# Will this change to a Trainium2 kernel pass its check?

The kernel runs 3 model parts in a row (sdxl, openelm, qwen317) on the 8 cores of one Trainium2 chip. It is written with Tile and Bass and kept as a source tree under src/, which a build step joins into one file. The check builds it, runs it in the instruction-level simulator with the race detector on, and compares the outputs with a reference. The source before the change passes.

## The change

~~~diff
--- a/src/schedule.py
+++ b/src/schedule.py
@@ -3,7 +3,7 @@
 from src.common.stream import Stream
 from src.openelm import attn as e_attn, ffn as e_ffn, hand_over, loads as e_loads, plan as e_plan, qkv as e_qkv, tables
 from src.qwen317 import ffn as q_ffn, intake as q_intake, loads as q_loads, plan as q_plan
-from src.sdxl import attn, cross_kv, ffn, loads as s_loads, plan as s_plan, qkv, rows
+from src.sdxl import attn, ffn, loads as s_loads, plan as s_plan, qkv, rows
 STEPS = ["setup", "s_self", "s_ckv", "s_mix", "s_oproj", "s_cq", "s_rows", "s_ag", "s_ffn", "s_rs", "e_in", "e_kv", "e_attn", "e_ag", "e_ffn", "e_rs",
          "q_in", "q_ag", "q_ffn", "q_rs", "q_sum", "end"]
 def plan(k):
@@ -25,7 +25,6 @@
         setup.load(k)
         attn.run(k)
         attn.exchange(k)
-        cross_kv.run(k)
         stream.go("wco", "gate", "up", hold=["opR", "ckR", "cvR"])
         rows.run(k)
         ffn.gather(k)
--- a/src/sdxl/attn.py
+++ b/src/sdxl/attn.py
@@ -38,7 +38,15 @@
         for kt in range(4):
             inst = s.pe.eng.transpose(pt[:, kt, 128 * j:128 * j + 128], t["P"][:, u % 4, 128 * kt:128 * kt + 128], t["ident"][:, :])
         self.turned[u] = s.pe.did(inst)
-        if j:
+        if hd == 4:
+            lane, cols = (s.act, s.dve)[j], slice(128 * j, 128 * j + 128)
+            n = lane.take(s.pe, self.turned[u], t["PT"][:, 0, :, cols], pt[:, :, cols])
+            s.ready(lane, n, s.k.pair[1])
+            if j:
+                self.put[hd] = lane, n
+            else:
+                s.pe.wait(lane, n)
+        elif j:
             lane = s.dve if hd % 2 else s.act
             if hd >= 2:
                 lane.wait(s.pe, self.mixed)
@@ -68,6 +76,7 @@
             if slots[-1] == 2:
                 lane = (s.dve, s.act)[(n + m) % 2]
                 used[lane.name] = lane, lane.take(s.pe, s.pe.did(inst), t[f"opS{m}"][:, a:a + width], ps[:, 0:width])
+                s.ready(*used[lane.name], s.k.pair[t.uses["attn"][f"out{m}"][n] // 2])
         for lane, n in used.values():
             s.ready(lane, n, t[f"opS{m}"])
 def run(k):
@@ -82,25 +91,27 @@
             heads.scores(u)
             if u < 4:
                 warm(s, 1 + u % 2, "attn")
-            source.go(0 if u < 4 else 2 if u == 6 else 4)
+            source.go((0, 0, 0, 0, 3, 3, 2, 3, 3, 2)[u])
             heads.normalize(u - 1)
             heads.turn(u - 2)
             if u == 6:
                 heads.mix(0)
         heads.normalize(9)
         put = source.take()
+        warm(s, 3, "attn")
         heads.turn(8)
         heads.mix(1)
         heads.turn(9)
-        s.pe.wait(s.act, max(put, heads.exp[9], heads.mixes[1]))
-        heads.project(0, (0, 1))
+        s.pe.wait(s.act, max(put, heads.exp[9]))
+        heads.project(0, (0,))
         heads.mix(2)
-        heads.project(1, (0, 1))
+        s.ready(s.act, heads.mixes[2], k.pair[2])
+        heads.project(0, (1,))
         heads.project(0, (2,))
-        heads.project(1, (2,))
+        heads.project(1, (0, 1, 2))
         s.finished(s.pe, "qT", "kTo", "kTr", "vo", "vr", "P", "PT", "ident", "mixS", "s_wo", "memT", "s_wckv")
-        s.finished(s.act, "P", "PT", "mixS", "st2", *k.pair)
-        s.finished(s.dve, "P", "PT", "st2", *k.pair)
+        s.finished(s.act, "P", "PT", "mixS", "st2")
+        s.finished(s.dve, "P", "PT", "st2")
 def exchange(k):
     t = k.t
     send_groups(k, [(sums_to_owners(t["opR"], [t["opS0"], t["opS1"]], 2), [t["opR"][:]]), cross_kv.sends(k)])
--- a/src/sdxl/cross_kv.py
+++ b/src/sdxl/cross_kv.py
@@ -1,17 +1,14 @@
 from src.common.arena import BF16
-from src.common.fold import add_row, halves
-from src.common.order import section
 from src.sdxl.config import CKV, KT_MEM
 RUN = 4
 def turn(s, half):
     t, n = s.k.t, KT_MEM // 2
-    ps = t.bank("ln1", "mem", half).bitcast(BF16).rearrange("p (k n) -> p k n", k=n)
+    ps = t.bank("qkv", "mem", half).bitcast(BF16).rearrange("p (k n) -> p k n", k=n)
     for i in range(n):
         g, j = divmod(n * half + i, RUN)
         first = 128 * RUN * g + j
         inst = s.pe.eng.transpose(ps[:, i, :], t["mem"][:, first:128 * RUN * (g + 1):RUN], t["ident"][:, :])
-    m = s.pe.did(inst)
-    return lambda: s.act.take(s.pe, m, t["memT"][:, n * half:n * half + n, :], ps)
+    s.act.take(s.pe, s.pe.did(inst), t["memT"][:, n * half:n * half + n, :], ps)
 class Products:
     def __init__(self, s):
         self.s, self.i = s, 0
@@ -27,17 +24,6 @@
         n = self.s.act.take(self.s.pe, self.made, self.s.k.t["ckvS"][:, :], self.ps)
         self.s.ready(self.s.act, n, self.s.k.t["ckvS"])
         return n
-def spread(s, i, pair):
-    n, lane = add_row(s, pair, s.k.t["rows6"][:, 2 + i, :], alone=True), (s.dve, s.act)[i % 2]
-    return lane, lane.take(s.pe, n, halves(s.k.t["norm4"][:, i, :]), pair[:, :, 0:320])
-def run(k):
-    t = k.t
-    with section(k, "spread_rows") as s:
-        for i in range(4):
-            spread(s, i, t.pair_of("cross_kv", "rows", i))
-        s.finished(s.pe, "rows6", "lanes2")
-        s.finished(s.act, "norm4", *k.pair)
-        s.finished(s.dve, "norm4", *k.pair)
 def sends(k):
     t = k.t
     return [(t[dst][:], t["ckvS"][:, CKV * i:CKV * i + CKV], "repeat", "R p f -> S p R f", {}) for i, dst in enumerate(("ckR", "cvR"))], [t["ckR"][:], t["cvR"][:]]
--- a/src/sdxl/ln1.py
+++ b/src/sdxl/ln1.py
@@ -2,7 +2,6 @@
 from src.common.consts import turn_vectors, vec
 from src.common.kernel import Act, Alu
 from src.common.warm import warm
-from src.sdxl import cross_kv
 from src.sdxl.config import EPS
 def stats(s, x, st, bn):
     dve = s.dve
@@ -40,13 +39,9 @@
     t, st, dve = s.k.t, s.k.t["st1"], s.dve
     s.act.eng.preload_act_table_set("natural_log_exp_and_others")
     copy = turn_vectors(s, 0, t.bank("ln1", "vectors"))
-    warm(s, 5, "ln1")
-    put_mem = cross_kv.turn(s, 0)
-    found = []
-    for j in range(2):
-        found.append(rstd(s, st[:, 4 * j:4 * j + 4], stats(s, t[f"x{j}"], st[:, 4 * j:4 * j + 4], st[:, 8 + 24 * j:32 + 24 * j].rearrange("p (a b) -> p a b", b=6))))
-        if j == 0:
-            put_mem()
+    warm(s, 10, "ln1")
+    found = [rstd(s, st[:, 4 * j:4 * j + 4], stats(s, t[f"x{j}"], st[:, 4 * j:4 * j + 4], st[:, 8 + 24 * j:32 + 24 * j].rearrange("p (a b) -> p a b", b=6)))
+             for j in range(2)]
     normed = []
     for j in range(2):
         dve.wait(s.act, found[j])
@@ -55,7 +50,5 @@
     copied = copy()
     dve.wait(dve, copied)
     s.act.wait(dve, copied)
-    ready = turn(s, normed)
-    cross_kv.turn(s, 1)()
-    return ready
+    return turn(s, normed)
 
--- a/src/sdxl/loads.py
+++ b/src/sdxl/loads.py
@@ -8,10 +8,10 @@
     out = {"x": []}
     for j in range(2):
         out["x"].append((t[f"x{j}"], t[f"x{j}"][:, :], x[bass.ds(half * 256 + 128 * j, 128), :]))
-    out["x"] += [(t["mem"], t["mem"][:, a:a + 1024], ins["sdxl_mem"][:, a:a + 1024]) for a in (0, 1024)]
     out["qkv"] = [(t["s_w" + n], t["s_w" + n][:].rearrange("p (g j) n -> p g j n", j=2), runs(ins["sdxl_w_" + n], 5, 2)) for n in "kvq"]
-    out["ckv"] = [(t["s_wckv"], t["s_wckv"][:, i].rearrange("p (g j) n -> p g j n", j=RUN), runs(ins[n], KT_MEM // RUN, RUN))
-                  for i, n in enumerate(("sdxl_w_ck", "sdxl_w_cv"))]
+    out["ckv"] = [(t["mem"], t["mem"][:], ins["sdxl_mem"][:, :])]
+    out["ckv"] += [(t["s_wckv"], t["s_wckv"][:, i].rearrange("p (g j) n -> p g j n", j=RUN), runs(ins[n], KT_MEM // RUN, RUN))
+                   for i, n in enumerate(("sdxl_w_ck", "sdxl_w_cv"))]
     wo, dst = ins["sdxl_w_o"], t["s_wo"]
     out["wo"] = [(dst, dst[:, 0:2, :], tiles(wo[0:256, :])), (dst, dst[0:64, 2, :], wo[256:320, :])]
     for n in ("cq", "co"):
--- a/src/sdxl/plan.py
+++ b/src/sdxl/plan.py
@@ -1,11 +1,11 @@
 from src.common.arena import F32, BF16
 BANKS = {
-    "ln1": [("turned", (0, 1, 2), ()), ("vectors", (7,), ()), ("spare", (6,), ()), ("mem", (5, 3), ())],
-    "qkv": [("spare", (6,), ()), ("k", (4, 5, 6), ("spare",)), ("v", (7, 0), ()), ("q", (1, 2, 3), ())],
+    "ln1": [("turned", (0, 1, 2), ()), ("vectors", (7,), ()), ("spare", (6,), ())],
+    "qkv": [("spare", (6,), ()), ("k", (4, 5, 6), ("spare",)), ("v", (7, 0), ()), ("q", (1, 2, 3), ()), ("mem", (4, 5), ("k",))],
     "attn": [("scores", (0, 1), ()), ("turned", (2, 3), ()), ("mixed", (4, 5, 4), ()), ("spare", (7,), ()), ("product", (6,), ()),
              ("out0", (0, 1, 7), ("scores", "spare")), ("out1", (3, 5, 6), ("turned", "mixed", "product"))],
-    "cross_kv": [("rows", tuple(range(8)), ())],
-    "rows": [("sums", (0, 1), ()), ("small", (2,), ()), ("turned", (3,), ()), ("vectors", (7,), ()), ("spare", (6,), ())],
+    "rows": [("sums", (0, 1), ()), ("spread", (2, 3, 4, 5, 6, 7, 2, 3), ()), ("vectors", (4,), ("spread",)), ("small", (2,), ("spread",)),
+             ("turned", (3,), ("spread",)), ("spare", (6,), ("spread",))],
     "cross": [("keys_turned", (7, 6), ()), ("queries", (4, 5), ()), ("queries_turned", (6,), ("keys_turned",)), ("scores", (0, 1, 2), ()),
               ("turned", (0, 1, 2), ("scores",)), ("spare", (3,), ()), ("mixed", (6, 7), ("queries_turned", "keys_turned")), ("next", (4, 5), ("queries",))],
     "ffn": [("spare", (7,), ()), ("ring", tuple(range(8)), ("spare",))],
@@ -28,7 +28,7 @@
     ("resid", 133376, [128, 640], F32, "s_oproj", "end"),
     ("rows6", 166912, [2, 6, 640], BF16, "setup", "s_rows"),
     ("row_down", 135936, [2, 640], BF16, "setup", "e_in"),
-    ("norm4", 161792, [128, 4, 640], BF16, "s_ckv", "s_rows"),
+    ("norm4", 161792, [128, 4, 640], BF16, "s_rows", "s_rows"),
     ("xg", 199680, [128, 640], F32, "s_rows", "s_rows"),
     ("opR", 37120, [64, 8, 640], BF16, "s_self", "s_oproj"),
     ("ckR", 141312, [128, 8, 160], BF16, "s_self", "s_rows"),
--- a/src/sdxl/qkv.py
+++ b/src/sdxl/qkv.py
@@ -2,7 +2,7 @@
 from src.common.matmul import accumulate
 from src.common.order import section
 from src.common.warm import warm
-from src.sdxl import ln1
+from src.sdxl import cross_kv, ln1
 from src.sdxl.config import HALF, HEADS, SCALE, SLOTS
 def run(k):
     t = k.t
@@ -11,7 +11,6 @@
         s.finished(pool, "kTo")
         pool.did(pool.eng.memset(t["kTo"][64:128, 2, :], 0.0))
         ready = ln1.run(s)
-        mem_put = act.n
         warm(s, 2, "qkv")
         hT = lambda kk: t["hT"][:, kk, :]
         def project(what, i, m, n, lhs, rhs, lane, out, scale=None):
@@ -22,15 +21,20 @@
             project("k", i, m, HALF, lambda kk: t["s_wk"][:, kk, cols], hT, (act, dve)[i % 2], t["kTo"][0:m, i, :])
         s.ready(act, act.n, t["kTo"])
         s.ready(dve, dve.n, t["kTo"])
+        keys = act.n, dve.n
         for j in range(2):
             project("v", j, 128, 64 * HEADS, lambda kk: t["hT"][:, kk, 128 * j:128 * j + 128], lambda kk: t["s_wv"][:, kk, :],
                     (dve, act)[j], t["vo"][:, j, :])
         s.ready(act, act.n, t["vo"])
         s.ready(dve, dve.n, t["vo"])
-        s.pe.wait(act, mem_put)
         for i, m in enumerate(SLOTS):
+            if i == 2:
+                s.pe.wait(act, keys[0])
+                s.pe.wait(dve, keys[1])
+                cross_kv.turn(s, 0)
             cols = slice(128 * i, 128 * i + m)
             project("q", i, m, HALF, lambda kk: t["s_wq"][:, kk, cols], hT, (dve, act)[i % 2], t["qT"][0:m, i, :], SCALE)
+        cross_kv.turn(s, 1)
         s.finished(s.pe, "s_wq", "s_wk", "s_wv", "hT", "xn0", "xn1", "ident", "vstage0", "mem")
         s.finished(act, "qT", "hT", "st1", "vecs0", "epsc", "memT", *k.pair)
         s.finished(dve, "qT", "hT", "st1", "vecs0", "x0", "x1", "xn0", "xn1", *k.pair)
--- a/src/sdxl/rows.py
+++ b/src/sdxl/rows.py
@@ -1,5 +1,5 @@
 from src.common.consts import turn_vectors
-from src.common.fold import halves, layer_norm, project, start_from, turn
+from src.common.fold import add_row, halves, layer_norm, project, start_from, turn
 from src.common.order import section
 from src.common.warm import warm
 from src.sdxl import cross
@@ -10,6 +10,18 @@
     t = s.k.t
     n = layer_norm(s, sums, n, t["norm4"][:, 2 * i, :], t["norm4"][:, 2 * i + 1, :], t["xg"], xn, t["stl"], t.bank("rows", "small"), "rows", EPS)
     return turn(s, xn, n, out, t.bank("rows", "turned")), keep(s, sums)
+def spread(s):
+    t, put = s.k.t, []
+    for i in range(4):
+        pair, lane = t.pair_of("rows", "spread", i), (s.dve, s.act)[i % 2]
+        if i == 3:
+            s.pe.wait(*put[0])
+        n = add_row(s, pair, t["rows6"][:, 2 + i, :], alone=True)
+        put.append((lane, lane.take(s.pe, n, halves(t["norm4"][:, i, :]), pair[:, :, 0:320])))
+    s.pe.wait(*put[1])
+    copied = turn_vectors(s, 1, t.bank("rows", "vectors"))()
+    s.pe.wait(*put[3])
+    return copied
 def add_partial(s, pair):
     t, counts = s.k.t, []
     for b in range(2):
@@ -23,10 +35,11 @@
 def run(k):
     t = k.t
     with section(k, "rows") as s:
-        copied = turn_vectors(s, 1, t.bank("rows", "vectors"))()
         sums = t.pair_of("rows", "sums")
+        start_from(s, sums, t["xr"], t["ident"], t["rows6"][:, 0, :])
+        copied = spread(s)
+        s.pe.wait(s.dve, copied)
         warm(s, 6, "rows")
-        start_from(s, sums, t["xr"], t["ident"], t["rows6"][:, 0, :])
         n = add_partial(s, sums)
         n, kept = norm(s, sums, n, 0, t["c_xn"], t["h2T"])
         cross.turn_keys(s, copied)
~~~

## Review

The diff reorders src/sdxl/attn.py most heavily: unit pair hd == 4 now copies PT in halves, a wait on mixes[1] is dropped and pair[1], pair[2] are marked ready early. Which waits guard the PT slots, the mixed banks and the out banks in the source before the change?

~~~text
$ cat -n src/sdxl/attn.py | sed -n '1,80p'
1	from src.common.arena import BF16
2	from src.common.consts import make_pairs
3	from src.common.exchange import send_groups, sums_to_owners
4	from src.common.order import section
5	from src.common.softmax import divide, exponentials, minus_max
6	from src.common.warm import warm
7	from src.sdxl import cross_kv
8	from src.sdxl.config import SLOTS
9	class Heads:
10	    def __init__(self, s):
11	        self.s = s
12	        self.exp, self.norm, self.turned, self.put, self.mixes = {}, {}, {}, {}, {}
13	    def cols(self, u):
14	        st = self.s.k.t["st2"]
15	        return st[:, 3 * u:3 * u + 1], st[:, 3 * u + 1:3 * u + 2], st[:, 3 * u + 2:3 * u + 3]
16	    def scores(self, u):
17	        s, t = self.s, self.s.k.t
18	        hd, j = u // 2, u % 2
19	        i, rows = hd // 2, slice(64 * (hd % 2), 64 * (hd % 2) + 64)
20	        ps, (nmax, tot, _) = t.bank("attn", "scores", u % 2), self.cols(u)
21	        if u > 1:
22	            s.pe.wait(s.act, self.exp[u - 2])
23	        for half, keys in enumerate((t["kTo"], t["kTr"])):
24	            inst = s.pe.eng.matmul(ps[:, 256 * half:256 * half + 256], t["qT"][rows, i, 128 * j:128 * j + 128], keys[rows, i, :], start=True, stop=True)
25	        n = minus_max(s, s.pe.did(inst), ps, nmax)
26	        if u >= 4:
27	            s.act.wait(s.pe, self.turned[u - 4])
28	        self.exp[u] = exponentials(s, n, [ps], [t["P"][:, u % 4, :]], nmax, tot)
29	    def normalize(self, u):
30	        _, tot, inv = self.cols(u)
31	        self.norm[u] = divide(self.s, self.exp[u], [self.s.k.t["P"][:, u % 4, :]], tot, inv)
32	    def turn(self, u):
33	        s, t, hd, j = self.s, self.s.k.t, u // 2, u % 2
34	        pt = t.bank("attn", "turned", hd % 2).bitcast(BF16).rearrange("p (k n) -> p k n", k=4)
35	        s.pe.wait(s.dve, self.norm[u])
36	        if hd >= 2:
37	            s.pe.wait(*self.put[hd - 2])
38	        for kt in range(4):
39	            inst = s.pe.eng.transpose(pt[:, kt, 128 * j:128 * j + 128], t["P"][:, u % 4, 128 * kt:128 * kt + 128], t["ident"][:, :])
40	        self.turned[u] = s.pe.did(inst)
41	        if j:
42	            lane = s.dve if hd % 2 else s.act
43	            if hd >= 2:
44	                lane.wait(s.pe, self.mixed)
45	            self.put[hd] = lane, lane.take(s.pe, self.turned[u], t["PT"][:, hd % 2], pt)
46	    def mix(self, i):
47	        s, t, m = self.s, self.s.k.t, SLOTS[i]
48	        heads = range(2 * i, 2 * i + m // 64)
49	        for hd in heads:
50	            s.pe.wait(*self.put[hd])
51	        mp = t.bank("attn", "mixed", i)[:, 0:256]
52	        for kt in range(4):
53	            v = (t["vo"], t["vr"])[kt // 2][:, kt % 2, :]
54	            for hd in heads:
55	                p = 64 * (hd % 2)
56	                inst = s.pe.eng.matmul(mp[p:p + 64, :], v[:, 64 * hd:64 * hd + 64], t["PT"][:, hd % 2, kt, :], start=kt == 0, stop=kt == 3)
57	        self.mixed = s.pe.did(inst)
58	        order = lambda ap, axes: ap.rearrange(f"p ({axes}) -> p r m t", r=8, m=2)
59	        self.mixes[i] = s.act.take(s.pe, self.mixed, order(t["mixS"][0:m, i, :], "m r t"), order(mp[0:m, :], "r m t"))
60	    def project(self, m, slots):
61	        s, t, used = self.s, self.s.k.t, {}
62	        for n, ps in enumerate(t.banks("attn", f"out{m}")):
63	            a, width = 512 * n, min(512, 1280 - 512 * n)
64	            for i in slots:
65	                s.pe.wait(s.act, self.mixes[i])
66	                rows = SLOTS[i]
67	                inst = s.pe.eng.matmul(ps[:, 0:width], t["mixS"][0:rows, i, 128 * m:128 * m + 128], t["s_wo"][0:rows, i, a:a + width], start=i == 0, stop=i == 2)
68	            if slots[-1] == 2:
69	                lane = (s.dve, s.act)[(n + m) % 2]
70	                used[lane.name] = lane, lane.take(s.pe, s.pe.did(inst), t[f"opS{m}"][:, a:a + width], ps[:, 0:width])
71	        for lane, n in used.values():
72	            s.ready(lane, n, t[f"opS{m}"])
73	def run(k):
74	    with section(k, "attn") as s:
75	        make_pairs(s)
76	        heads, source = Heads(s), cross_kv.Products(s)
77	        heads.scores(0)
78	        heads.scores(1)
79	        warm(s, 8, "attn")
80	        heads.normalize(0)
~~~

The lines showed that line 56 of attn.py reads PT at hd % 2, so mix(1) reads half 0 for head 2, and old line 45 copies only at j = 1, behind line 44 for hd >= 2. The new branch copies head 4 into half 0 at j = 0. Lines 81 on: does mix(1) come before or after turn(8)?

~~~text
$ cat -n src/sdxl/attn.py | sed -n '73,125p'
73	def run(k):
74	    with section(k, "attn") as s:
75	        make_pairs(s)
76	        heads, source = Heads(s), cross_kv.Products(s)
77	        heads.scores(0)
78	        heads.scores(1)
79	        warm(s, 8, "attn")
80	        heads.normalize(0)
81	        for u in range(2, 10):
82	            heads.scores(u)
83	            if u < 4:
84	                warm(s, 1 + u % 2, "attn")
85	            source.go(0 if u < 4 else 2 if u == 6 else 4)
86	            heads.normalize(u - 1)
87	            heads.turn(u - 2)
88	            if u == 6:
89	                heads.mix(0)
90	        heads.normalize(9)
91	        put = source.take()
92	        heads.turn(8)
93	        heads.mix(1)
94	        heads.turn(9)
95	        s.pe.wait(s.act, max(put, heads.exp[9], heads.mixes[1]))
96	        heads.project(0, (0, 1))
97	        heads.mix(2)
98	        heads.project(1, (0, 1))
99	        heads.project(0, (2,))
100	        heads.project(1, (2,))
101	        s.finished(s.pe, "qT", "kTo", "kTr", "vo", "vr", "P", "PT", "ident", "mixS", "s_wo", "memT", "s_wckv")
102	        s.finished(s.act, "P", "PT", "mixS", "st2", *k.pair)
103	        s.finished(s.dve, "P", "PT", "st2", *k.pair)
104	def exchange(k):
105	    t = k.t
106	    send_groups(k, [(sums_to_owners(t["opR"], [t["opS0"], t["opS1"]], 2), [t["opR"][:]]), cross_kv.sends(k)])
~~~

mix(1) at line 93 follows turn(8) at line 92, so the new early copy of head 4 puts bytes in PT half 0 before head 2 is mixed. Hazards: (a) that overwrite, (b) bank 6 product and source.take, (c) bank releases of pair, (d) mem, norm4 placement, (e) rows banks. What shape and life has PT, and which tiles lie beside norm4 and mem?

~~~text
$ cat -n src/sdxl/plan.py | sed -n '1,75p'
1	from src.common.arena import F32, BF16
2	BANKS = {
3	    "ln1": [("turned", (0, 1, 2), ()), ("vectors", (7,), ()), ("spare", (6,), ()), ("mem", (5, 3), ())],
4	    "qkv": [("spare", (6,), ()), ("k", (4, 5, 6), ("spare",)), ("v", (7, 0), ()), ("q", (1, 2, 3), ())],
5	    "attn": [("scores", (0, 1), ()), ("turned", (2, 3), ()), ("mixed", (4, 5, 4), ()), ("spare", (7,), ()), ("product", (6,), ()),
6	             ("out0", (0, 1, 7), ("scores", "spare")), ("out1", (3, 5, 6), ("turned", "mixed", "product"))],
7	    "cross_kv": [("rows", tuple(range(8)), ())],
8	    "rows": [("sums", (0, 1), ()), ("small", (2,), ()), ("turned", (3,), ()), ("vectors", (7,), ()), ("spare", (6,), ())],
9	    "cross": [("keys_turned", (7, 6), ()), ("queries", (4, 5), ()), ("queries_turned", (6,), ("keys_turned",)), ("scores", (0, 1, 2), ()),
10	              ("turned", (0, 1, 2), ("scores",)), ("spare", (3,), ()), ("mixed", (6, 7), ("queries_turned", "keys_turned")), ("next", (4, 5), ("queries",))],
11	    "ffn": [("spare", (7,), ()), ("ring", tuple(range(8)), ("spare",))],
12	    "sum": [("sums", (6, 7), ()), ("spare", (4,), ())],
13	}
14	REGIONS = [
15	    ("s_wq", 0, [128, 10, 320], BF16, "setup", "s_self"),
16	    ("s_wk", 6400, [128, 10, 320], BF16, "setup", "s_self"),
17	    ("s_wv", 12800, [128, 10, 320], BF16, "setup", "s_self"),
18	    ("s_wckv", 19200, [128, 2, 16, 160], BF16, "setup", "s_self"),
19	    ("s_wo", 29440, [128, 3, 1280], BF16, "setup", "s_self"),
20	    *((f"opS{m}", 47360 + 2560 * m, [128, 1280], BF16, "s_self", "s_mix") for m in range(2)),
21	    ("s_wcq", 60160, [128, 10, 1280], BF16, "setup", "s_cq"),
22	    ("s_wco", 85760, [128, 10, 1280], BF16, "setup", "s_rows"),
23	    ("s_wg", 0, [128, 10, 640], BF16, "s_mix", "s_ffn"),
24	    ("s_wu", 12800, [128, 10, 640], BF16, "s_mix", "s_ffn"),
25	    ("s_wdn", 111360, [128, 5, 1280], BF16, "s_mix", "s_ffn"),
26	    ("permS", 130304, [128, 128], BF16, "setup", "e_in"),
27	    ("stl", 132352, [128, 20], F32, "s_rows", "s_rows"),
28	    ("resid", 133376, [128, 640], F32, "s_oproj", "end"),
29	    ("rows6", 166912, [2, 6, 640], BF16, "setup", "s_rows"),
30	    ("row_down", 135936, [2, 640], BF16, "setup", "e_in"),
31	    ("norm4", 161792, [128, 4, 640], BF16, "s_ckv", "s_rows"),
32	    ("xg", 199680, [128, 640], F32, "s_rows", "s_rows"),
33	    ("opR", 37120, [64, 8, 640], BF16, "s_self", "s_oproj"),
34	    ("ckR", 141312, [128, 8, 160], BF16, "s_self", "s_rows"),
35	    ("cvR", 143872, [128, 8, 160], BF16, "s_self", "s_rows"),
36	    ("h3Ra", 146432, [128, 8, 320], BF16, "s_ag", "s_ffn"),
37	    ("h3Rb", 151552, [128, 8, 320], BF16, "s_ag", "s_ffn"),
38	    ("rsR", 156672, [128, 8, 640], BF16, "s_rs", "e_in"),
39	    ("y0R", 166912, [128, 8, 640], BF16, "s_ffn", "end"),
40	    *((f"x{j}", 156672 + 2560 * j, [128, 1280], BF16, "setup", "s_self") for j in range(2)),
41	    *((f"xn{j}", 161792 + 2560 * j, [128, 1280], BF16, "s_self", "s_self") for j in range(2)),
42	    ("st1", 132608, [128, 64], F32, "s_self", "s_self"),
43	    ("st2", 132864, [128, 30], F32, "s_self", "s_self"),
44	    ("hT", 177152, [128, 10, 256], BF16, "s_self", "s_self"),
45	    ("qT", 187392, [128, 3, 256], BF16, "s_self", "s_self"),
46	    ("kTo", 188928, [128, 3, 256], BF16, "s_self", "s_self"),
47	    ("kTr", 190464, [128, 3, 256], BF16, "s_self", "s_self"),
48	    ("vo", 192000, [128, 2, 320], BF16, "s_self", "s_self"),
49	    ("vr", 193280, [128, 2, 320], BF16, "s_self", "s_self"),
50	    ("P", 194560, [128, 4, 512], BF16, "s_self", "s_self"),
51	    ("PT", 198656, [128, 2, 4, 256], BF16, "s_self", "s_self"),
52	    ("mixS", 202752, [128, 3, 256], BF16, "s_self", "s_self"),
53	    ("xr", 204800, [128, 640], BF16, "setup", "s_oproj"),
54	    ("mem", 111360, [128, 2048], BF16, "setup", "s_self"),
55	    ("memT", 115456, [128, 16, 128], BF16, "s_self", "s_self"),
56	    ("ckvS", 146432, [128, 320], BF16, "s_self", "s_mix"),
57	    ("ckT", 179712, [128, 10, 128], BF16, "s_rows", "s_rows"),
58	    ("c_xn", 182272, [128, 640], BF16, "s_rows", "s_rows"),
59	    ("h2T", 183552, [128, 10, 64], BF16, "s_rows", "s_rows"),
60	    ("cq", 184832, [128, 640], BF16, "s_rows", "s_rows"),
61	    ("cqT", 186112, [128, 10, 64], BF16, "s_rows", "s_rows"),
62	    ("cmT", 187392, [128, 10, 64], BF16, "s_rows", "s_rows"),
63	    ("cP", 194560, [128, 10, 128], BF16, "s_rows", "s_rows"),
64	    ("cPT", 197120, [128, 10, 128], BF16, "s_rows", "s_rows"),
65	    ("stc", 132864, [128, 32], F32, "s_rows", "s_rows"),
66	    ("f_xn", 177152, [128, 640], BF16, "s_rows", "s_rows"),
67	    ("h3S", 178432, [128, 10, 64], BF16, "s_rows", "s_ag"),
68	    ("hid", 187392, [128, 5, 512], BF16, "s_ffn", "s_ffn"),
69	    ("gel", 192512, [128, 2, 512], BF16, "s_ffn", "s_ffn"),
70	    *((f"rsS{m}", 194560 + 2560 * m, [128, 1280], BF16, "s_ffn", "s_rs") for m in range(4)),
71	    ("y0", 204800, [128, 640], BF16, "e_in", "end"),
72	]
~~~

From the names the diff changes, the guards of PSUM pairs and PT sit in ready, finished, take and wait. Where in src are these helpers defined, together with every mention of PT, mem and norm4 by subscript?

~~~text
$ grep -rnE 'def (ready|finished|take|wait|pair_of|bank|banks|did|make_pairs|section|add_row|halves|start_from|turn_vectors|load|go|warm)\b|t\["(PT|mem|memT|norm4)"\]' src
src/sdxl/cross_kv.py:12:        inst = s.pe.eng.transpose(ps[:, i, :], t["mem"][:, first:128 * RUN * (g + 1):RUN], t["ident"][:, :])
src/sdxl/cross_kv.py:14:    return lambda: s.act.take(s.pe, m, t["memT"][:, n * half:n * half + n, :], ps)
src/sdxl/cross_kv.py:19:    def go(self, n):
src/sdxl/cross_kv.py:22:            inst = s.pe.eng.matmul(self.ps.rearrange("p (a n) -> p a n", a=2), t["memT"][:, kk, :], t["s_wckv"][:, :, kk, :], start=kk == 0, stop=kk == KT_MEM - 1)
src/sdxl/cross_kv.py:26:    def take(self):
src/sdxl/cross_kv.py:32:    return lane, lane.take(s.pe, n, halves(s.k.t["norm4"][:, i, :]), pair[:, :, 0:320])
src/sdxl/attn.py:45:            self.put[hd] = lane, lane.take(s.pe, self.turned[u], t["PT"][:, hd % 2], pt)
src/sdxl/attn.py:56:                inst = s.pe.eng.matmul(mp[p:p + 64, :], v[:, 64 * hd:64 * hd + 64], t["PT"][:, hd % 2, kt, :], start=kt == 0, stop=kt == 3)
src/sdxl/rows.py:11:    n = layer_norm(s, sums, n, t["norm4"][:, 2 * i, :], t["norm4"][:, 2 * i + 1, :], t["xg"], xn, t["stl"], t.bank("rows", "small"), "rows", EPS)
src/sdxl/loads.py:11:    out["x"] += [(t["mem"], t["mem"][:, a:a + 1024], ins["sdxl_mem"][:, a:a + 1024]) for a in (0, 1024)]
src/common/warm.py:1:def warm(s, n, stage):
src/common/arena.py:19:    def banks(self, stage, use):
src/common/arena.py:21:    def bank(self, stage, use, i=0):
src/common/arena.py:23:    def pair_of(self, stage, use, i=0):
src/common/banks.py:5:    def take(self):
src/common/stream.py:22:    def go(self, *steps, hold=()):
src/common/order.py:9:    def did(self, inst):
src/common/order.py:13:    def wait(self, lane, n=None):
src/common/order.py:24:    def take(self, pe, n, out, src, scale=None):
src/common/order.py:33:    def ready(self, lane, n, *tensors):
src/common/order.py:35:    def finished(self, lane, *tensors):
src/common/order.py:41:def section(k, name):
src/common/setup.py:19:def load(k):
src/common/consts.py:42:def make_pairs(s):
src/common/consts.py:66:def turn_vectors(s, group, bank):
src/common/fold.py:4:def halves(ap):
src/common/fold.py:6:def start_from(s, pair, resid, ident, bias):
src/common/fold.py:10:def add_row(s, pair, row, alone=False):
src/build.py:158:def load(name):
~~~

plan.py line 51 gives PT two halves, so heads 2 and 4 share half 0, and line 41 ends xn in s_self before norm4. For PT the grep shows a writer only at attn.py line 45. What do wait, take, ready and finished in order.py do, and can the scheduler or a lane reorder copy and mix?

~~~text
$ cat -n src/common/order.py | sed -n '1,75p'
1	from contextlib import contextmanager
2	from concourse import mybir
3	class Lane:
4	    def __init__(self, name, eng, sem):
5	        self.name, self.eng, self.sem = name, eng, sem
6	        self.start()
7	    def start(self):
8	        self.n, self.seen = 0, {}
9	    def did(self, inst):
10	        inst.then_inc(self.sem, 1)
11	        self.n += 1
12	        return self.n
13	    def wait(self, lane, n=None):
14	        n = lane.n if n is None else n
15	        if self.seen.get(lane.name, 0) < n:
16	            self.eng.wait_ge(lane.sem, n)
17	            self.seen[lane.name] = n
18	    def copy(self, out, src, scale=None):
19	        if self.name == "act":
20	            return self.did(self.eng.copy(out, src) if scale is None else self.eng.activation(out, src, mybir.ActivationFunctionType.Copy, scale=scale))
21	        if scale is None:
22	            return self.did(self.eng.tensor_copy(out, src))
23	        return self.did(self.eng.tensor_scalar(out=out, in0=src, scalar1=scale, scalar2=None, op0=mybir.AluOpType.mult))
24	    def take(self, pe, n, out, src, scale=None):
25	        self.wait(pe, n)
26	        return self.copy(out, src, scale)
27	class Section:
28	    def __init__(self, k, done):
29	        self.k, self.done, self.last = k, done, []
30	        self.pe, self.act, self.dve, self.pool = (k.lanes[n] for n in ("pe", "act", "dve", "pool"))
31	        for lane in k.lanes.values():
32	            lane.start()
33	    def ready(self, lane, n, *tensors):
34	        self.done.setdefault((lane.sem, n), []).extend(t[:] for t in tensors)
35	    def finished(self, lane, *tensors):
36	        self.last.append((lane, [self.k.t[t] if isinstance(t, str) else t for t in tensors]))
37	    def close(self):
38	        for lane, tensors in self.last:
39	            self.ready(lane, lane.n, *tensors)
40	@contextmanager
41	def section(k, name):
42	    done = {}
43	    with k.tc.tile_critical(name=name, done=done):
44	        s = Section(k, done)
45	        yield s
46	        s.close()
~~~

The diff releases PSUM pairs one by one in attn.py and adds uses of t.uses and pair_of, and plan.py lines 3 to 8 list for each use its banks and the uses it may take them over from. What does arena.py check about banks and regions, and would the changed plan rows be accepted?

~~~text
$ cat -n src/common/arena.py | sed -n '1,75p'
1	from concourse import mybir
2	F32, BF16 = mybir.dt.float32, mybir.dt.bfloat16
3	SLAB = 212480
4	SIZE = {F32: 4, BF16: 2}
5	class Arena:
6	    def __init__(self, nc, steps):
7	        self.nc, self.steps, self.regions, self.at, self.uses = nc, steps, [], {}, {}
8	        slab = nc.alloc_sbuf_tensor("arena", [128, SLAB // 4], F32)
9	        self.base = nc.lookup_mloc(slab).addr
10	        self.pair = [nc.alloc_psum_tensor(f"pair{i}", [128, 2, 512], F32) for i in range(4)]
11	    def plan_banks(self, table):
12	        for stage, uses in table.items():
13	            holder = {}
14	            for use, banks, leaving in uses:
15	                for q in banks:
16	                    assert holder.get(q, use) in (use, *leaving), f"{stage}: {use} takes bank {q} of {holder[q]}"
17	                    holder[q] = use
18	            self.uses[stage] = {use: banks for use, banks, _ in uses}
19	    def banks(self, stage, use):
20	        return [self.pair[q // 2][:, q % 2, :] for q in self.uses[stage][use]]
21	    def bank(self, stage, use, i=0):
22	        return self.banks(stage, use)[i]
23	    def pair_of(self, stage, use, i=0):
24	        a, b = self.uses[stage][use][2 * i:2 * i + 2]
25	        assert a % 2 == 0 and b == a + 1
26	        return self.pair[a // 2]
27	    def place(self, name, offset, shape, dtype, first, last):
28	        size = SIZE[dtype]
29	        for n in shape[1:]:
30	            size *= n
31	        a, b = self.steps.index(first), self.steps.index(last)
32	        assert a <= b and name not in self.at, f"{name}: {first} comes after {last}, or a name used twice"
33	        assert offset % 32 == 0 and offset + size <= SLAB, f"{name}: [{offset}, {offset + size}) does not fit"
34	        for other, lo, hi, c, d in self.regions:
35	            clash = offset < hi and lo < offset + size and a <= d and c <= b
36	            assert not clash, f"{name} and {other} share bytes while both are live"
37	        self.regions.append((name, offset, offset + size, a, b))
38	        self.at[name] = self.nc.alloc_sbuf_tensor_at(name, list(shape), dtype, offset=self.base + offset)
39	    def place_all(self, table):
40	        for row in table:
41	            self.place(*row)
42	    def __getitem__(self, name):
43	        return self.at[name]
~~~

The diff moves the mem transposes into banks 4 and 5 of the qkv stage behind waits on keys. Which project calls write and read those banks in qkv.py, and which of them stand after the new transposes?

~~~text
$ cat -n src/sdxl/qkv.py | sed -n '1,60p'
1	from src.common.exchange import to_sibling
2	from src.common.matmul import accumulate
3	from src.common.order import section
4	from src.common.warm import warm
5	from src.sdxl import ln1
6	from src.sdxl.config import HALF, HEADS, SCALE, SLOTS
7	def run(k):
8	    t = k.t
9	    with section(k, "qkv") as s:
10	        act, dve, pool = s.act, s.dve, s.pool
11	        s.finished(pool, "kTo")
12	        pool.did(pool.eng.memset(t["kTo"][64:128, 2, :], 0.0))
13	        ready = ln1.run(s)
14	        mem_put = act.n
15	        warm(s, 2, "qkv")
16	        hT = lambda kk: t["hT"][:, kk, :]
17	        def project(what, i, m, n, lhs, rhs, lane, out, scale=None):
18	            ps = t.bank("qkv", what, i)[0:m, 0:n]
19	            lane.take(s.pe, accumulate(s, ps, lhs, rhs, ready, ready=ready), out, ps, scale)
20	        for i, m in enumerate(SLOTS):
21	            cols = slice(128 * i, 128 * i + m)
22	            project("k", i, m, HALF, lambda kk: t["s_wk"][:, kk, cols], hT, (act, dve)[i % 2], t["kTo"][0:m, i, :])
23	        s.ready(act, act.n, t["kTo"])
24	        s.ready(dve, dve.n, t["kTo"])
25	        for j in range(2):
26	            project("v", j, 128, 64 * HEADS, lambda kk: t["hT"][:, kk, 128 * j:128 * j + 128], lambda kk: t["s_wv"][:, kk, :],
27	                    (dve, act)[j], t["vo"][:, j, :])
28	        s.ready(act, act.n, t["vo"])
29	        s.ready(dve, dve.n, t["vo"])
30	        s.pe.wait(act, mem_put)
31	        for i, m in enumerate(SLOTS):
32	            cols = slice(128 * i, 128 * i + m)
33	            project("q", i, m, HALF, lambda kk: t["s_wq"][:, kk, cols], hT, (dve, act)[i % 2], t["qT"][0:m, i, :], SCALE)
34	        s.finished(s.pe, "s_wq", "s_wk", "s_wv", "hT", "xn0", "xn1", "ident", "vstage0", "mem")
35	        s.finished(act, "qT", "hT", "st1", "vecs0", "epsc", "memT", *k.pair)
36	        s.finished(dve, "qT", "hT", "st1", "vecs0", "x0", "x1", "xn0", "xn1", *k.pair)
37	def exchange(k):
38	    t = k.t
39	    to_sibling(k, "siblings", [(t["kTr"], t["kTo"]), (t["vr"], t["vo"])])
~~~

The diff moves spreading of the rows into rows.py with pair_of from arena.py and halves and add_row from fold.py. Which banks do add_row and start_from write, and on what waits do they rely?

~~~text
$ cat -n src/common/fold.py | sed -n '1,60p'
1	from src.common.arena import BF16
2	from src.common.kernel import Act, Alu
3	from src.common.warm import warm
4	def halves(ap):
5	    return ap.rearrange("p (a n) -> p a n", a=2)
6	def start_from(s, pair, resid, ident, bias):
7	    for b in range(2):
8	        s.pe.eng.matmul(pair[:, b, 0:320], ident[:, :], resid[:, 320 * b:320 * b + 320], start=True, stop=False)
9	    add_row(s, pair, bias)
10	def add_row(s, pair, row, alone=False):
11	    for b in range(2):
12	        inst = s.pe.eng.matmul(pair[:, b, 0:320], s.k.t["lanes2"][:, :], row[:, 320 * b:320 * b + 320], start=alone, stop=alone)
13	    return s.pe.did(inst)
14	def project(s, pair, lhs, w, steps, first=True):
15	    pe = s.pe
16	    for i in steps:
17	        for b in range(2):
18	            for c in range(2):
19	                col = 640 * c + 320 * b
20	                inst = pe.eng.matmul(pair[64 * c:64 * c + 64, b, 0:320], lhs(i), w(i)[:, col:col + 320],
21	                                     start=first and i == steps[0], stop=i == steps[-1])
22	    return pe.did(inst)
23	def layer_norm(s, pair, n, gain, bias, xg, xn, st, small, stage, eps):
24	    k, pe, act, dve = s.k, s.pe, s.act, s.dve
25	    bn, mom, tot = st[:, 0:12].rearrange("p (a b) -> p a b", b=6), st[:, 12:14], st[:, 14:18]
26	    warm(s, 5, stage)
27	    for b in range(2):
28	        dve.wait(pe, n[b])
29	        m = dve.did(dve.eng.bn_stats(out=bn[:, b, :], in_=pair[:, b, 0:320]))
30	    dve.wait(dve, m)
31	    dve.wait(dve, dve.did(dve.eng.bn_aggr(out=mom, in_=bn)))
32	    m = dve.did(dve.eng.scalar_tensor_tensor(out=mom[:, 1:2], in0=mom[:, 0:1], scalar=mom[:, 0:1], in1=mom[:, 1:2], op0=Alu.mult, op1=Alu.add))
33	    pe.wait(dve, m)
34	    m = pe.did(pe.eng.matmul(small[:, 0:2], k.t["pair2"][:, :], mom, start=True, stop=True))
35	    warm(s, 6, stage)
36	    dve.wait(pe, m)
37	    dve.wait(dve, dve.did(dve.eng.tensor_copy(tot[:, 0:2], small[:, 0:2])))
38	    m = dve.did(dve.eng.scalar_tensor_tensor(out=tot[:, 2:3], in0=tot[:, 0:1], scalar=tot[:, 0:1], in1=tot[:, 1:2], op0=Alu.mult, op1=Alu.subtract))
39	    act.wait(dve, m)
40	    r = tot[:, 3:4]
41	    act.wait(act, act.did(act.eng.activation(r, tot[:, 2:3], Act.Ln, scale=-1.0, bias=k.eps[eps])))
42	    a = act.did(act.eng.activation(r, r, Act.Exp, scale=-0.5))
43	    dve.wait(dve, dve.did(dve.eng.scalar_tensor_tensor(out=halves(xg[:]), in0=pair[:, :, 0:320], scalar=tot[:, 0:1], in1=halves(gain), op0=Alu.subtract, op1=Alu.mult)))
44	    dve.wait(act, a)
45	    return dve.did(dve.eng.scalar_tensor_tensor(out=xn[:], in0=xg[:], scalar=r, in1=bias, op0=Alu.mult, op1=Alu.add))
46	def turn(s, xn, n, out, bank):
47	    k, pe, dve = s.k, s.pe, s.dve
48	    ps = bank.bitcast(BF16)[:, 0:640].rearrange("p (j n) -> p j n", j=5)
49	    pe.wait(dve, n)
50	    for j in range(5):
51	        inst = pe.eng.transpose(ps[:, j, :], xn[:, 128 * j:128 * j + 128], k.t["ident"][:, :])
52	    dve.wait(pe, pe.did(inst))
53	    return dve.did(dve.eng.tensor_copy(out[:].rearrange("p (c j) n -> p j c n", c=2), ps.rearrange("p j (c n) -> p j c n", c=2)))
~~~

order.py line 24 shows take only waits for PE and copies, so nothing reorders the head 4 copy behind mix(1); arena.py line 16 admits the new bank rows, and qkv.py frees banks 4 and 5 by keys. Open: mem now arrives in step ckv. Where does schedule.py start that step relative to qkv.run?

~~~text
$ cat -n src/schedule.py | sed -n '1,60p'
1	from src.common import consts, setup
2	from src.common.order import section
3	from src.common.stream import Stream
4	from src.openelm import attn as e_attn, ffn as e_ffn, hand_over, loads as e_loads, plan as e_plan, qkv as e_qkv, tables
5	from src.qwen317 import ffn as q_ffn, intake as q_intake, loads as q_loads, plan as q_plan
6	from src.sdxl import attn, cross_kv, ffn, loads as s_loads, plan as s_plan, qkv, rows
7	STEPS = ["setup", "s_self", "s_ckv", "s_mix", "s_oproj", "s_cq", "s_rows", "s_ag", "s_ffn", "s_rs", "e_in", "e_kv", "e_attn", "e_ag", "e_ffn", "e_rs",
8	         "q_in", "q_ag", "q_ffn", "q_rs", "q_sum", "end"]
9	def plan(k):
10	    for table in (consts.REGIONS, s_plan.REGIONS, e_plan.REGIONS, q_plan.REGIONS):
11	        k.t.place_all(table)
12	    for table in (s_plan.BANKS, e_plan.BANKS, q_plan.BANKS):
13	        k.t.plan_banks(table)
14	    return Stream(k, s_loads.loads(k) | e_loads.loads(k) | q_loads.loads(k))
15	def run(k):
16	    stream = plan(k)
17	    with k.tc.manual_schedule():
18	        stream.go("x", "qkv")
19	        stream.go("ckv", "wo", "wcq")
20	        setup.load_first(k)
21	        with section(k, "constants") as s:
22	            consts.make(s)
23	        qkv.run(k)
24	        qkv.exchange(k)
25	        setup.load(k)
26	        attn.run(k)
27	        attn.exchange(k)
28	        cross_kv.run(k)
29	        stream.go("wco", "gate", "up", hold=["opR", "ckR", "cvR"])
30	        rows.run(k)
31	        ffn.gather(k)
32	        setup.burst(k, "small_tables", k.pool, tables.small_loads(k))
33	        stream.go("down", "e_qkv", "e_wo", hold=["h3Ra", "h3Rb"])
34	        ffn.run(k)
35	        ffn.exchange(k)
36	        hand_over.finish(k)
37	        stream.go("e_up", hold=["rsR"])
38	        with e_qkv.exchange(k):
39	            hand_over.run(k)
40	        stream.go("q_gate0", "q_gate1", hold=["kvR"])
41	        e_attn.run(k)
42	        e_ffn.gather(k)
43	        stream.go("e_down", "q_up0", "q_up1", hold=["e_hRa", "e_hRb"])
44	        with e_ffn.exchange(k):
45	            e_ffn.run(k)
46	        stream.go("q_down0", hold=["e_rsR"])
47	        q_intake.run(k)
48	        q_ffn.gather(k)
49	        q_intake.own_out(k)
50	        q_intake.send_out(k)
51	        stream.go("q_down1", hold=["q_hR"])
52	        hand_over.store_out(k)
53	        q_intake.store_out(k)
54	        q_ffn.run(k)
55	        q_ffn.exchange(k)
56	        q_ffn.finish(k)
~~~

Line 19 of schedule.py starts ckv before qkv.run at line 23, so mem is requested before its transposes. Open: rows.py now spreads norm rows in its own section. Which readers of norm4, rows6 and banks 2 to 7 follow, and does rows.run list rows6, lanes2 and norm4 as finished?

~~~text
$ cat -n src/sdxl/rows.py | sed -n '1,60p'
1	from src.common.consts import turn_vectors
2	from src.common.fold import halves, layer_norm, project, start_from, turn
3	from src.common.order import section
4	from src.common.warm import warm
5	from src.sdxl import cross
6	from src.sdxl.config import EPS, KT
7	def keep(s, pair):
8	    return s.dve.did(s.dve.eng.tensor_copy(halves(s.k.t["resid"][:]), pair[:, :, 0:320]))
9	def norm(s, sums, n, i, xn, out):
10	    t = s.k.t
11	    n = layer_norm(s, sums, n, t["norm4"][:, 2 * i, :], t["norm4"][:, 2 * i + 1, :], t["xg"], xn, t["stl"], t.bank("rows", "small"), "rows", EPS)
12	    return turn(s, xn, n, out, t.bank("rows", "turned")), keep(s, sums)
13	def add_partial(s, pair):
14	    t, counts = s.k.t, []
15	    for b in range(2):
16	        for g in range(4):
17	            for h in range(2):
18	                for c in range(2):
19	                    lanes = slice(64 * c + 32 * h, 64 * c + 32 * h + 32)
20	                    inst = s.pe.eng.matmul(pair[lanes, b, 0:320], t["permS"][0:64, 64 * c:64 * c + 32], t["opR"][:, 2 * g + h, 320 * b:320 * b + 320], start=False, stop=g == 3)
21	        counts.append(s.pe.did(inst))
22	    return counts
23	def run(k):
24	    t = k.t
25	    with section(k, "rows") as s:
26	        copied = turn_vectors(s, 1, t.bank("rows", "vectors"))()
27	        sums = t.pair_of("rows", "sums")
28	        warm(s, 6, "rows")
29	        start_from(s, sums, t["xr"], t["ident"], t["rows6"][:, 0, :])
30	        n = add_partial(s, sums)
31	        n, kept = norm(s, sums, n, 0, t["c_xn"], t["h2T"])
32	        cross.turn_keys(s, copied)
33	        q = cross.queries(s, n)
34	        sums = t.pair_of("cross", "next")
35	        cross.attend(s, q, kept)
36	        n = project(s, sums, lambda i: t["cmT"][:, i, :], lambda i: t["s_wco"][:, i, :], range(KT), first=False)
37	        n, kept = norm(s, sums, [n, n], 1, t["f_xn"], t["h3S"])
38	        s.ready(s.dve, n, t["h3S"])
39	        s.finished(s.pe, "opR", "permS", "xr", "rows6", "lanes2", "resid", "identf", "ident", "pair2", "h2T", "s_wco", "ckR", "cq", "cqT", "ckT",
40	                   "cvR", "cP", "cPT", "cmT", "c_xn", "f_xn", "stl", "vstage1", *k.pair)
41	        s.finished(s.act, "cq", "stl", "epsc", "stc", "cP", "cPT", "cmT", "ckT")
42	        s.finished(s.dve, "resid", "norm4", "xg", "vecs1", "h2T", "cq", "cqT", "ckT", "stc", "stl", "cP", "cPT", "cmT",
43	                   "c_xn", "f_xn", *k.pair)
~~~

rows.py lines 39 to 43 list norm4 under dve and pairs under PE and dve; act, which spread gives norm4 rows 1 and 3, is listed for neither, but put[1] and put[3] are awaited. Open: how does the library treat several done entries for one tensor?

~~~text
$ grep -rnE 'tile_critical|\bdone\b.*(items|tensor|assert|raise|dict)|for .* in done' lib/concourse
(library or docs, not printed)
~~~

The grep pointed to tile_rust.pyi, line 849, with the done argument at line 854. Lines 845 to 920: may one tensor stand under several counts, and which entry counts?

~~~text
$ cat -n lib/concourse/tile_rust.pyi | sed -n '845,920p'
(library or docs, not printed)
~~~

The stub lines gave the signature of done, with pairs of a semaphore and a count as keys and lists of AP as values; they did not show how several entries for one tensor combine, so that point stays open. Does the run show wrong values?

## Verdict

1. The change copies head 4 into PT by query halves, one per turn, releases PSUM pairs earlier, moves the mem transposes into qkv and norm row spreading into rows.
2. PT is [128, 2, 4, 256] (plan.py:51). Heads 2 and 4 share half 0: mix reads PT at hd % 2 (attn.py:56), and mix(1) covers heads 2 and 3.
3. Before, turn(8) had j = 0 and copied nothing; the copy came in turn(9), after mix(1) (attn.py:41, 92-94) and a wait on mixed.
4. Now turn(8) has act write columns 0 to 127 of half 0, and PE waits for that copy before it issues mix(1). take waits only on PE (order.py:24-26). Head 2 is thus mixed for its first 128 queries with head 4's probabilities. The accesses are ordered, so this is no race, and the bytes are written, so it is no bad read.
5. The qkv banks 4 and 5 are guarded by the new keys waits; mem's step starts before qkv.run (schedule.py:19, 23).
6. The rows banks satisfy arena.py:16. Waits on put[0], put[1], put[3] and copied guard their reuse; norm4 meets xn0 and xn1 in no shared step.
7. mixes[1] is still awaited by project (attn.py:65) before project(1) takes bank 5.
8. Open: how done combines several counts for one pair; likely harmless. The overwrite in step 4 weighs most and gives wrong values.

Forecast: wrong values.

## The check

~~~text
tile_stack_sdxl_openelm_qwen317.py: 41 modules, 1606 lines
Relative error of output 0 in the simulator: 1.590e-01
Relative error of output 1 in the simulator: 1.764e-01
Relative error of output 2 in the simulator: 1.981e-01
E   AssertionError: relative error 1.589844e-01 > 2e-2 in output 0
E   assert 0.15898436281395426 < 0.02
1 failed
~~~

## Finding the cause

The result shows relative error 1.590e-01 in output 0 and no race message, which fits the overwrite of PT half 0 but does not name it. The changed attn.py decides: does turn(8) there stand before mix(1), and what awaits the PE count of mix(1) if both lines change places?

~~~text
$ cat -n src/sdxl/attn.py | sed -n '32,111p'
32	    def turn(self, u):
33	        s, t, hd, j = self.s, self.s.k.t, u // 2, u % 2
34	        pt = t.bank("attn", "turned", hd % 2).bitcast(BF16).rearrange("p (k n) -> p k n", k=4)
35	        s.pe.wait(s.dve, self.norm[u])
36	        if hd >= 2:
37	            s.pe.wait(*self.put[hd - 2])
38	        for kt in range(4):
39	            inst = s.pe.eng.transpose(pt[:, kt, 128 * j:128 * j + 128], t["P"][:, u % 4, 128 * kt:128 * kt + 128], t["ident"][:, :])
40	        self.turned[u] = s.pe.did(inst)
41	        if hd == 4:
42	            lane, cols = (s.act, s.dve)[j], slice(128 * j, 128 * j + 128)
43	            n = lane.take(s.pe, self.turned[u], t["PT"][:, 0, :, cols], pt[:, :, cols])
44	            s.ready(lane, n, s.k.pair[1])
45	            if j:
46	                self.put[hd] = lane, n
47	            else:
48	                s.pe.wait(lane, n)
49	        elif j:
50	            lane = s.dve if hd % 2 else s.act
51	            if hd >= 2:
52	                lane.wait(s.pe, self.mixed)
53	            self.put[hd] = lane, lane.take(s.pe, self.turned[u], t["PT"][:, hd % 2], pt)
54	    def mix(self, i):
55	        s, t, m = self.s, self.s.k.t, SLOTS[i]
56	        heads = range(2 * i, 2 * i + m // 64)
57	        for hd in heads:
58	            s.pe.wait(*self.put[hd])
59	        mp = t.bank("attn", "mixed", i)[:, 0:256]
60	        for kt in range(4):
61	            v = (t["vo"], t["vr"])[kt // 2][:, kt % 2, :]
62	            for hd in heads:
63	                p = 64 * (hd % 2)
64	                inst = s.pe.eng.matmul(mp[p:p + 64, :], v[:, 64 * hd:64 * hd + 64], t["PT"][:, hd % 2, kt, :], start=kt == 0, stop=kt == 3)
65	        self.mixed = s.pe.did(inst)
66	        order = lambda ap, axes: ap.rearrange(f"p ({axes}) -> p r m t", r=8, m=2)
67	        self.mixes[i] = s.act.take(s.pe, self.mixed, order(t["mixS"][0:m, i, :], "m r t"), order(mp[0:m, :], "r m t"))
68	    def project(self, m, slots):
69	        s, t, used = self.s, self.s.k.t, {}
70	        for n, ps in enumerate(t.banks("attn", f"out{m}")):
71	            a, width = 512 * n, min(512, 1280 - 512 * n)
72	            for i in slots:
73	                s.pe.wait(s.act, self.mixes[i])
74	                rows = SLOTS[i]
75	                inst = s.pe.eng.matmul(ps[:, 0:width], t["mixS"][0:rows, i, 128 * m:128 * m + 128], t["s_wo"][0:rows, i, a:a + width], start=i == 0, stop=i == 2)
76	            if slots[-1] == 2:
77	                lane = (s.dve, s.act)[(n + m) % 2]
78	                used[lane.name] = lane, lane.take(s.pe, s.pe.did(inst), t[f"opS{m}"][:, a:a + width], ps[:, 0:width])
79	                s.ready(*used[lane.name], s.k.pair[t.uses["attn"][f"out{m}"][n] // 2])
80	        for lane, n in used.values():
81	            s.ready(lane, n, t[f"opS{m}"])
82	def run(k):
83	    with section(k, "attn") as s:
84	        make_pairs(s)
85	        heads, source = Heads(s), cross_kv.Products(s)
86	        heads.scores(0)
87	        heads.scores(1)
88	        warm(s, 8, "attn")
89	        heads.normalize(0)
90	        for u in range(2, 10):
91	            heads.scores(u)
92	            if u < 4:
93	                warm(s, 1 + u % 2, "attn")
94	            source.go((0, 0, 0, 0, 3, 3, 2, 3, 3, 2)[u])
95	            heads.normalize(u - 1)
96	            heads.turn(u - 2)
97	            if u == 6:
98	                heads.mix(0)
99	        heads.normalize(9)
100	        put = source.take()
101	        warm(s, 3, "attn")
102	        heads.turn(8)
103	        heads.mix(1)
104	        heads.turn(9)
105	        s.pe.wait(s.act, max(put, heads.exp[9]))
106	        heads.project(0, (0,))
107	        heads.mix(2)
108	        s.ready(s.act, heads.mixes[2], k.pair[2])
109	        heads.project(0, (1,))
110	        heads.project(0, (2,))
111	        heads.project(1, (0, 1, 2))
~~~

The lines show turn(8) at line 102 before mix(1) at line 103, and a copy at lines 42 and 43 that waits for turned[8]; with the two exchanged, that PE count is larger than mixed of mix(1). Does the check pass once mix(1) precedes turn(8)?

The message names a relative error of 1.589844e-01 in output 0, with no race and no bad read. In attn.py, the new branch at lines 41 to 48 makes turn(8) copy head 4's first 128 queries into PT half 0. Line 48 has PE wait for that copy, and line 103 then issues mix(1), whose line 64 reads PT at hd % 2, half 0 for head 2. Head 2 has not been mixed yet, so its values are weighted for those queries by head 4's probabilities. Before the change turn(8) only transposed into PSUM, and the copy followed mix(1). The branch for hd == 4 set it off, with the call order of lines 102 and 103 left as it was.

~~~diff
--- a/src/sdxl/attn.py
+++ b/src/sdxl/attn.py
@@ -99,8 +99,8 @@
         heads.normalize(9)
         put = source.take()
         warm(s, 3, "attn")
+        heads.mix(1)
         heads.turn(8)
-        heads.mix(1)
         heads.turn(9)
         s.pe.wait(s.act, max(put, heads.exp[9]))
         heads.project(0, (0,))
~~~

The check likely passes. PE issues mix(1) before the transposes of turn(8), and act waits for turned[8], a later PE count than that of mix(1), before it writes PT half 0. The early halves, the early pair releases and the moved mem and row work stay as the change made them.

~~~text
tile_stack_sdxl_openelm_qwen317.py: 41 modules, 1606 lines
Relative error of output 0 in the simulator: 4.892e-03
Relative error of output 1 in the simulator: 6.229e-03
Relative error of output 2 in the simulator: 7.330e-03
1 passed
~~~

The fix was run again with one part left out at a time (lines of the changed kernel):
- src/sdxl/attn.py:102: needed; without it: E   KeyError: 1
- src/sdxl/attn.py:103: needed; without it: E   AssertionError: relative error 1.589844e-01 > 2e-2 in output 0

## Why

In src/sdxl/attn.py the changed turn(8) has act copy head 4's first 128 queries into half 0 of PT, and PE waits for that copy before it issues mix(1). mix(1) reads PT at hd % 2, so head 2 is read from half 0, whose first 128 columns by then hold head 4. The check reported relative error 1.589844e-01 in output 0. With mix(1) moved ahead of turn(8), the only patch, it passed at 4.892e-03; with the later mix(1) call kept as well, the error was 1.589844e-01 again.

To carry away: the check failed when mix(1) read head 2 from PT half 0 after a copy of head 4 into that half, and passed when head 4 was copied there after mix(1), as in the source before the change and the version that passed.

Read before the verdict: src/sdxl/attn.py:1-80, src/sdxl/attn.py:73-125, src/sdxl/plan.py:1-75, src/common/order.py:1-75, src/common/arena.py:1-75, src/sdxl/qkv.py:1-60, src/common/fold.py:1-60, src/schedule.py:1-60, src/sdxl/rows.py:1-60, lib/concourse/tile_rust.pyi:845-920.
